# Will this change to a Trainium2 kernel pass its check?

The kernel runs 3 model parts in a row (loftr, wavlm, wan) on the 8 cores of one Trainium2 chip. It is written with Tile and Bass and kept as a source tree under src/, which a build step joins into one file. The check builds it, runs it in the instruction-level simulator with the race detector on, and compares the outputs with a reference. The source before the change passes.

## The change

~~~diff
--- a/src/schedule.py
+++ b/src/schedule.py
@@ -39,39 +39,38 @@
     with s.block(h, "stream_loftr_o", gate=l["l_got"]):
         loftr_front.later_loads(s, l, ins, ("o", "mup"))
     loftr.queries(h, k, l)
-    with h.section("small_wavlm", [s.late]):
-        wavlm_loads.small_loads(h, s.late, nc.scalar, k, w, ins)
     loftr.prefix(h, k, l)
     exchange.scatter(tc, (l["l_pab"][:, :], l["l_pre"][:, :]), pattern=exchange.ROWS)
     loftr.inside(h, k, l)
     wan.mem_columns(h, k, n)
-    with h.section("small_wan", [s.late]):
-        wan_loads.vector_rows(h, s.late, nc.scalar, k["rows2"], ins)
-    with s.block(h, "stream_wavlm", gate=l["l_pab"]):
+    with s.block(h, "stream_wavlm", gate=l["l_pab"], small=s.late):
         loftr_front.later_loads(s, l, ins, ("mdown",))
+        wavlm_loads.bias_loads(s.late, nc.sync, w, ins)
         wavlm_loads.loads(s, w, ins, ("k", "v", "q"))
+        wavlm_loads.small_loads(h, s.late, nc.sync, k, w, ins)
+        wan_loads.vector_rows(h, s.late, nc.sync, k["rows2"], ins)
         wan_loads.slot_columns(h, s, n, ins)
     loftr.closing(h, k, l, n)
     with s.block(h, "stream_wavlm_o"):
         wavlm_loads.loads(s, w, ins, ("o",))
-    wavlm.vector_table(h, k, w)
-    wan.cond(h, k, n)
     wavlm.project(h, s, k, w, l["l_y"], l["l_y"][:, :, 0:NA])
     exchange.gather(tc, (flat(w["w_kg"]), flat3(w["w_ks"])), (w["w_vg"][:, :, :], w["w_vs"][:, :]))
     loftr.rows_out(h, k, l)
-    wan.keep_warm(h, k, 14)
+    wavlm.vector_table(h, k, w)
+    wan.keep_warm(h, k, 10)
     exchange.quiet_gather(
         tc, n["n_kv2g"][:, :, :, :, :].rearrange("p t a r c -> p (t a) r c"), flat(n["n_kvs2"], "p t a c -> p (t a) c"),
         "R p j c -> S p j R c", w["w_vg"][:, :, :])
-    wavlm.attention(h, s, k, w, l["l_y"], l["l_y"][:, :, 0:NA])
+    wavlm.attention(h, k, w, l["l_y"], l["l_y"][:, :, 0:NA])
     with s.block(h, "stream_mod", gate=w["w_vg"], small=s.late):
         wavlm_loads.ffn_loads(s, w, ins)
         wan_loads.mod_columns(s, n, ins, 0)
         wan_loads.mod_columns(s, n, ins, 1)
         wan_loads.late_small(h, s.late, nc.sync, n, ins)
     exchange.gather(tc, *((flat(w[f"w_xg{c}"]), flat3(w[f"w_nb{c}"])) for c in range(2)))
+    wan.cond(h, k, n)
     wan.modulation(h, k, n)
-    wan.cross_keys(h, k, n)
+    wan.rope_tables(h, k, n)
     exchange.gather(tc, (n["n_modg"][:, :].rearrange("p (r c) -> p r c", r=8), n["n_msend"][:, :]), stream="mod")
     exchange.quiet_gather(tc, y0_all[:, :, :], l["l_ynat"][:, :], "R p f -> S R p f", w["w_xg1"][:, :, :, :])
     with s.block(h, "stream_slots", gate=w["w_xg1"]):
@@ -79,44 +78,47 @@
     wavlm.feed_forward(h, k, w)
     exchange.scatter(tc, *((flat(w[f"w_parts{c}"]), flat(w[f"w_part{c}"])) for c in range(2)))
     wan.spread(h, k, n)
-    wan.fold(h, n, range(0, 6))
+    wan.fold(h, n, range(0, 3))
     wan.keep_warm(h, k, 8)
     with s.block(h, "stream_o", gate=w["w_parts1"]):
-        wan_loads.square(s, n, ins, "o", range(0, 2))
+        wan_loads.square(s, n, ins, "cq", range(3, 4))
     wavlm.finish(h, k, w)
     wan.input_norm(h, k, n, w)
     exchange.gather(tc, (flat(n["n_ng"]), flat3(n["n_wn"])))
-    wan.rope_tables(h, k, n)
+    wan.fold(h, n, range(3, 6))
+    wan.keep_warm(h, k, 12)
     with s.block(h, "stream_cq", gate=n["n_ng"]):
-        wan_loads.square(s, n, ins, "cq", range(3, 4))
-        wan_loads.square(s, n, ins, "o", range(2, 3))
-    wan.keep_warm(h, k, 8)
+        wan_loads.square(s, n, ins, "o", range(0, 2))
     wan.queries_keys(h, k, n)
     exchange.gather(tc, (n["n_sg"][:, :], n["n_srow"][:, :]), pattern="R p f -> S (R p) f")
     wan.values_rope(h, k, n)
     wan.keep_warm(h, k, 6, bank=5)
     with s.block(h, "stream_co", gate=n["n_sg"]):
-        wan_loads.square(s, n, ins, "o", range(3, 4))
-        wan_loads.square(s, n, ins, "co", range(0, 2))
+        wan_loads.square(s, n, ins, "o", range(2, 4))
+        wan_loads.square(s, n, ins, "co", range(0, 3))
     wan.self_attention(h, k, n)
     exchange.scatter(tc, (flat(n["n_recv"]), flat(n["n_send"])))
-    wan.keep_warm(h, k, 10)
+    wan.normal_keys(h, k, n)
+    wan.turn_keys(h, k, n)
+    wan.keep_warm(h, k, 3)
     wan.zeros(h, n)
     wavlm.rows_out(h, k, w)
     with s.block(h, "stream_last", gate=n["n_recv"]):
-        wan_loads.square(s, n, ins, "co", range(2, 4))
+        wan_loads.square(s, n, ins, "co", range(3, 4))
     wan.token_stages(h, k, n, w)
     with s.block(h, "stream_ffn"):
         wan_loads.feed_forward(s, n, ins)
     exchange.gather(tc, *((flat(n[f"n_hg{c}"]), flat3(n[f"n_h3{c}"])) for c in range(4)))
     exchange.quiet_gather(tc, y1_all[:, :, :], w["w_ynat"][:, :], "R p f -> S R p f", n["n_hg3"][:, :, :, :])
+    y0 = outs[0]
+    gate = nc.sync.keepalive_nop([nc.sync.lower_ap(n["n_hg3"][:, :, :, :])])
+    with tc.issue_after(gate.ins):
+        nc.sync.dma_start(out=y0[0:512, :].rearrange("(r p) f -> r p f", p=NA), in_=y0_all[:, 0:NA, :])
+        nc.sync.dma_start(out=y0[512:640, :].rearrange("(r p) f -> r p f", p=NB), in_=y0_all[:, NA:, :])
+        nc.sync.dma_start(out=outs[1][:, :].rearrange("(r p) f -> r p f", p=NA), in_=y1_all[:, :, :])
     wan.keep_warm(h, k, 10)
     wan.feed_forward(h, k, n)
     exchange.scatter(tc, *((flat(n[f"n_parts{c}"]), flat(n[f"n_part{c}"])) for c in range(4)))
-    y0 = outs[0]
-    nc.scalar.dma_start(out=y0[0:512, :].rearrange("(r p) f -> r p f", p=NA), in_=y0_all[:, 0:NA, :])
-    nc.scalar.dma_start(out=y0[512:640, :].rearrange("(r p) f -> r p f", p=NB), in_=y0_all[:, NA:, :])
-    nc.scalar.dma_start(out=outs[1][:, :].rearrange("(r p) f -> r p f", p=NA), in_=y1_all[:, :, :])
     wan.finish(h, k, n)
     exchange.gather(tc, (n["n_yall"][:, :, :], n["n_ynat"][:, :]))
     for half in range(2):
--- a/src/wan/crosskv.py
+++ b/src/wan/crosskv.py
@@ -34,29 +34,26 @@
         lane, copy = (act, nc.scalar.copy) if tt else (dve, nc.vector.tensor_copy)
         lane.wait(h.pe, counts[tt])
         lane.holds(t["n_kvs2"], at=lane.up(copy(t["n_kvs2"][:, tt, :, :], bank[:, 0:384].rearrange("p (a c) -> p a c", a=2))))
-def keys(h, k, t, banks):
+def _rows(t, tt):
+    return t["n_kv2g"][:, tt, 0, :, :].rearrange("p r c -> p (r c)")
+def normal_keys(h, k, t):
+    nc, act, dve = h.nc, h.act, h.dve
+    vecs = k["vecs2"]
+    nc.vector.tensor_tensor(t["n_gg"][:, :], vecs[:, G_CQ : G_CQ + 12], vecs[:, G_CK : G_CK + 12], ALU.mult)
+    for tt in range(2):
+        act.then(nc.scalar.activation(t["n_junk"][:, :], _rows(t, tt), ACT.Square, accum_out=t["n_r2"][:, tt : tt + 1]))
+    dve.wait(act, norms.rsqrt(h, t["n_r2"][:, :], t["n_r2"][:, :], 1.0 / D, EPS))
+    for tt in range(2):
+        ins = nc.vector.tensor_scalar(_rows(t, tt), _rows(t, tt), t["n_r2"][:, tt : tt + 1], None, ALU.mult)
+    dve.up(ins)
+def turn_keys(h, k, t, banks):
     nc, pe, act, dve = h.nc, h.pe, h.act, h.dve
-    vecs = k["vecs2"]
-    dve.up(nc.vector.tensor_tensor(t["n_gg"][:, :], vecs[:, G_CQ : G_CQ + 12], vecs[:, G_CK : G_CK + 12], ALU.mult))
-    gains = dve.n
-    for tt in range(2):
-        src = t["n_kv2g"][:, tt, 0, :, :].rearrange("p r c -> p (r c)")
-        act.then(nc.scalar.activation(t["n_junk"][:, :], src, ACT.Square, accum_out=t["n_r2"][:, tt : tt + 1]))
-    scale = norms.rsqrt(h, t["n_r2"][:, :], t["n_r2"][:, :], 1.0 / D, EPS)
-    dve.wait(act, scale)
-    for tt in range(2):
-        src = t["n_kv2g"][:, tt, 0, :, :].rearrange("p r c -> p (r c)")
-        ins = nc.vector.tensor_scalar(src, src, t["n_r2"][:, tt : tt + 1], None, ALU.mult)
-    pe.wait(dve, dve.up(ins))
-    act.wait(dve, gains)
-    free = {}
-    for b in range(3):
-        bank = banks[b]
+    for b, bank in enumerate(banks):
         view = bank[:, :].bitcast(BF16)
         for i in range(4):
             head = b * 4 + i
             for tt in range(2):
-                src = t["n_kv2g"][:, tt, 0, :, :].rearrange("p r c -> p (r c)")[:, head * 128 : head * 128 + 128]
+                src = _rows(t, tt)[:, head * 128 : head * 128 + 128]
                 ins = nc.tensor.transpose(view[:, i * 256 + tt * 128 : i * 256 + tt * 128 + 128], src, k["ident"][:, :])
         turned = pe.up(ins)
         lane = act if b % 2 else dve
--- a/src/wan/layer.py
+++ b/src/wan/layer.py
@@ -26,12 +26,17 @@
         h.pe.holds(*_names(t, "mem", "memT"), k["ident"], *h.bank[0:3])
         h.act.holds(t["n_memT"], h.bank[1])
         h.dve.holds(t["n_memT"], h.bank[0], h.bank[2])
-def cross_keys(h, k, t):
-    with h.section("wan_keys"):
-        crosskv.keys(h, k, t, h.bank[0:3])
+def normal_keys(h, k, t):
+    with h.section("wan_normal_keys"):
+        crosskv.normal_keys(h, k, t)
+        h.act.holds(*_names(t, "kv2g", "junk", "r2"))
+        h.dve.holds(*_names(t, "kv2g", "gg", "r2"), k["vecs2"])
+def turn_keys(h, k, t):
+    with h.section("wan_turn_keys"):
+        crosskv.turn_keys(h, k, t, h.bank[0:3])
         h.pe.holds(t["n_kv2g"], k["ident"], *h.bank[0:3])
-        h.act.holds(*_names(t, "kv2g", "junk", "r2", "gg", "k2T"), *h.bank[0:3])
-        h.dve.holds(*_names(t, "kv2g", "gg", "r2", "k2T"), k["vecs2"], *h.bank[0:3])
+        h.act.holds(*_names(t, "gg", "k2T"), h.bank[1])
+        h.dve.holds(*_names(t, "gg", "k2T"), h.bank[0], h.bank[2])
 def spread(h, k, t):
     with h.section("wan_spread"):
         mod.slot_bias(h, k, t, h.bank[5], mod.spread(h, t))
--- a/src/wavlm/attend.py
+++ b/src/wavlm/attend.py
@@ -2,14 +2,15 @@
 from src.common import attend
 from src.wavlm.config import N
 BF16 = mybir.dt.bfloat16
-def window_attention(h, s, k, t):
+def window_attention(h, k, t):
     nc, pe, act, dve = h.nc, h.pe, h.act, h.dve
     first = (h.me(nc.tensor) // 4) * 4
-    window = h.me(nc.sync) // 4
+    mine = h.me(nc.gpsimd) // 4
     vg = t["w_vg"][:, :, :].rearrange("p (w a b) f -> p w a b f", w=2, a=2)
     for b in range(2):
-        s.v.up(nc.sync.dma_start(out=t["w_vn"][b * 64 : b * 64 + 64, :, :], in_=vg[:, window, :, b, :]), 16)
-    s.v.holds(t["w_vn"], t["w_vg"])
+        ins = nc.gpsimd.tensor_copy(t["w_vn"][b * 64 : b * 64 + 64, :, :], vg[:, mine, :, b, :])
+    values = h.pool.up(ins)
+    h.pool.holds(t["w_vn"], t["w_vg"], at=values)
     def score(pair, out):
         nc.tensor.matmul(out, lhsT=k["flip"][:, :], rhs=t["w_pos"][:, pair, :], start=True, stop=False, skip_group_check=True)
         return nc.tensor.matmul(
@@ -19,7 +20,7 @@
     done = attend.weights(
         h, k, score=score, banks=h.bank[0:3], p=t["w_p"], pT=t["w_pT"], neg=t["w_neg"], total=t["w_sum"], turn_banks=h.bank[3:5],
     )
-    pe.wait(s.v, s.v.n)
+    pe.wait(h.pool, values)
     for part in range(2):
         bank = h.bank[part]
         pe.wait(*done[part])
--- a/src/wavlm/layer.py
+++ b/src/wavlm/layer.py
@@ -21,10 +21,10 @@
         h.nc.gpsimd.memset(k["rows2"][:, :], 0.0)
         h.pool.up(h.nc.gpsimd.memset(t["w_qbd"][:, :, :, :], 0.0))
         h.pool.holds(t["w_qbd"], k["rows2"])
-def attention(h, s, k, t, src, view):
-    with h.section("wavlm_attend", [s.v]):
+def attention(h, k, t, src, view):
+    with h.section("wavlm_attend"):
         used = [*h.bank[0:5], *h.bank[6:8]]
-        attend.window_attention(h, s, k, t)
+        attend.window_attention(h, k, t)
         close.project(h, k, t, view)
         h.table(GELU)
         h.pe.holds(*_names(t, "kg", "qbd", "pos", "p", "vn", "pT", "mixT", "wo", "bias", "x1b", "sq"), *used)
--- a/src/wavlm/qkv.py
+++ b/src/wavlm/qkv.py
@@ -9,13 +9,15 @@
 def ffn_loads(s, t, ins):
     for name in ("up", "down"):
         s.halves(("w", name), t["w_w" + name], ins["wavlm_w_" + name], parts=1)
+def bias_loads(lane, engine, t, ins):
+    for i, b in enumerate(("b_q", "b_k", "b_v", "b_o", "b_down")):
+        if b != "b_v":
+            lane.up(engine.dma_start(out=t["w_bias"][:, i, :], in_=ins["wavlm_" + b].rearrange("(n p) -> n p", p=128)), 16)
+    lane.up(engine.dma_start(out=t["w_bv"][0:1, :], in_=ins["wavlm_b_v"].unsqueeze(0)), 16)
+    lane.holds(t["w_bias"], t["w_bv"])
 def small_loads(h, lane, engine, k, t, ins):
     def up(dst, src):
         lane.up(engine.dma_start(out=dst, in_=src), 16)
-    for i, b in enumerate(("b_q", "b_k", "b_v", "b_o", "b_down")):
-        if b != "b_v":
-            up(t["w_bias"][:, i, :], ins["wavlm_" + b].rearrange("(n p) -> n p", p=128))
-    up(t["w_bv"][0:1, :], ins["wavlm_b_v"].unsqueeze(0))
     me = h.me(engine)
     pos = ins["wavlm_pos_bias"]
     for hh in range(2):
@@ -24,7 +26,7 @@
     for name, row in (("g_a", 0), ("b_a", 6), ("g_m", 12), ("b_m", 18), ("b_up", 24)):
         vec = ins["wavlm_" + name].rearrange("(n p) -> n p", p=128)
         up(k["rows2"][row : row + vec.shape[0], :], vec)
-    lane.holds(t["w_bias"], t["w_pos"], t["w_bv"], k["rows2"])
+    lane.holds(t["w_pos"], k["rows2"])
 def project(h, s, k, t, x):
     nc, pe, act, dve = h.nc, h.pe, h.act, h.dve
     def product(bank, name, row):
~~~

## Review

The change moves small loads from the scalar queue to sync, splits cross keys in two sections, moves the w_vn copy to gpsimd and moves the y0 and y1 stores behind a gate. This call is to find out the old order of sections, stream blocks and exchanges in src/schedule.py, and which lanes and gates the blocks use.

~~~text
$ cat -n src/schedule.py | sed -n '1,80p'
1	from src.common import consts, exchange
2	from src.common.arena import Arena, BF16
3	from src.common.lanes import Hands, Lane
4	from src.common.stream import Stream
5	from src.loftr import front as loftr_front
6	from src.loftr import layer as loftr
7	from src.loftr import plan as loftr_plan
8	from src.loftr.config import NA, NB
9	from src.wan import layer as wan
10	from src.wan import loads as wan_loads
11	from src.wan import plan as wan_plan
12	from src.wavlm import layer as wavlm
13	from src.wavlm import plan as wavlm_plan
14	from src.wavlm import qkv as wavlm_loads
15	def flat(t, pattern="p a b c -> p a (b c)"):
16	    return t[:, :, :, :].rearrange(pattern)
17	def flat3(t):
18	    return t[:, :, :].rearrange("p a b -> p (a b)")
19	def run(tc, ins, outs):
20	    nc = tc.nc
21	    arena = Arena(nc)
22	    h = Hands(tc)
23	    s = Stream(tc)
24	    s.small, s.rows, s.late, s.v = (Lane(tc, None, n) for n in ("small", "rows", "late", "v"))
25	    k = arena.plan(consts.ROWS)
26	    l, w, n = arena.plan(loftr_plan.ROWS), arena.plan(wavlm_plan.ROWS), arena.plan(wan_plan.ROWS)
27	    ins = {name: v[:] for name, v in ins.items()}
28	    ins["table"] = nc.inline_tensor(consts.table_data(), name="table_in")[:, :]
29	    ins["percore"] = nc.inline_tensor(consts.per_core_data().reshape(8 * 128, consts.PER_CORE), name="percore_in")[:, :]
30	    y0_all = nc.dram_tensor("y0_all", [8, 80, 768], BF16)
31	    y1_all = nc.dram_tensor("y1_all", [8, 64, 768], BF16)
32	    loftr.opening(h, s, k, l, ins)
33	    with s.block(h, "stream_loftr", small=s.late):
34	        wan_loads.mem_rows(s, n, ins)
35	        wan_loads.cross_columns(s, n, ins)
36	        wan_loads.bias_rows(s.late, nc.sync, n, ins)
37	    wavlm.zeros(h, k, w)
38	    exchange.scatter(tc, (l["l_got"][:, :], l["l_send"][:, :]), pattern=exchange.ROWS)
39	    with s.block(h, "stream_loftr_o", gate=l["l_got"]):
40	        loftr_front.later_loads(s, l, ins, ("o", "mup"))
41	    loftr.queries(h, k, l)
42	    with h.section("small_wavlm", [s.late]):
43	        wavlm_loads.small_loads(h, s.late, nc.scalar, k, w, ins)
44	    loftr.prefix(h, k, l)
45	    exchange.scatter(tc, (l["l_pab"][:, :], l["l_pre"][:, :]), pattern=exchange.ROWS)
46	    loftr.inside(h, k, l)
47	    wan.mem_columns(h, k, n)
48	    with h.section("small_wan", [s.late]):
49	        wan_loads.vector_rows(h, s.late, nc.scalar, k["rows2"], ins)
50	    with s.block(h, "stream_wavlm", gate=l["l_pab"]):
51	        loftr_front.later_loads(s, l, ins, ("mdown",))
52	        wavlm_loads.loads(s, w, ins, ("k", "v", "q"))
53	        wan_loads.slot_columns(h, s, n, ins)
54	    loftr.closing(h, k, l, n)
55	    with s.block(h, "stream_wavlm_o"):
56	        wavlm_loads.loads(s, w, ins, ("o",))
57	    wavlm.vector_table(h, k, w)
58	    wan.cond(h, k, n)
59	    wavlm.project(h, s, k, w, l["l_y"], l["l_y"][:, :, 0:NA])
60	    exchange.gather(tc, (flat(w["w_kg"]), flat3(w["w_ks"])), (w["w_vg"][:, :, :], w["w_vs"][:, :]))
61	    loftr.rows_out(h, k, l)
62	    wan.keep_warm(h, k, 14)
63	    exchange.quiet_gather(
64	        tc, n["n_kv2g"][:, :, :, :, :].rearrange("p t a r c -> p (t a) r c"), flat(n["n_kvs2"], "p t a c -> p (t a) c"),
65	        "R p j c -> S p j R c", w["w_vg"][:, :, :])
66	    wavlm.attention(h, s, k, w, l["l_y"], l["l_y"][:, :, 0:NA])
67	    with s.block(h, "stream_mod", gate=w["w_vg"], small=s.late):
68	        wavlm_loads.ffn_loads(s, w, ins)
69	        wan_loads.mod_columns(s, n, ins, 0)
70	        wan_loads.mod_columns(s, n, ins, 1)
71	        wan_loads.late_small(h, s.late, nc.sync, n, ins)
72	    exchange.gather(tc, *((flat(w[f"w_xg{c}"]), flat3(w[f"w_nb{c}"])) for c in range(2)))
73	    wan.modulation(h, k, n)
74	    wan.cross_keys(h, k, n)
75	    exchange.gather(tc, (n["n_modg"][:, :].rearrange("p (r c) -> p r c", r=8), n["n_msend"][:, :]), stream="mod")
76	    exchange.quiet_gather(tc, y0_all[:, :, :], l["l_ynat"][:, :], "R p f -> S R p f", w["w_xg1"][:, :, :, :])
77	    with s.block(h, "stream_slots", gate=w["w_xg1"]):
78	        wan_loads.square(s, n, ins, "cq", range(0, 3))
79	    wavlm.feed_forward(h, k, w)
80	    exchange.scatter(tc, *((flat(w[f"w_parts{c}"]), flat(w[f"w_part{c}"])) for c in range(2)))
~~~

Lines 42 to 79 of src/schedule.py showed small_wavlm and small_wan as own sections on the scalar queue, ahead of stream_wavlm gated by l_pab. This call is to find out the rest of the old order from line 80 on.

~~~text
$ cat -n src/schedule.py | sed -n '80,124p'
80	    exchange.scatter(tc, *((flat(w[f"w_parts{c}"]), flat(w[f"w_part{c}"])) for c in range(2)))
81	    wan.spread(h, k, n)
82	    wan.fold(h, n, range(0, 6))
83	    wan.keep_warm(h, k, 8)
84	    with s.block(h, "stream_o", gate=w["w_parts1"]):
85	        wan_loads.square(s, n, ins, "o", range(0, 2))
86	    wavlm.finish(h, k, w)
87	    wan.input_norm(h, k, n, w)
88	    exchange.gather(tc, (flat(n["n_ng"]), flat3(n["n_wn"])))
89	    wan.rope_tables(h, k, n)
90	    with s.block(h, "stream_cq", gate=n["n_ng"]):
91	        wan_loads.square(s, n, ins, "cq", range(3, 4))
92	        wan_loads.square(s, n, ins, "o", range(2, 3))
93	    wan.keep_warm(h, k, 8)
94	    wan.queries_keys(h, k, n)
95	    exchange.gather(tc, (n["n_sg"][:, :], n["n_srow"][:, :]), pattern="R p f -> S (R p) f")
96	    wan.values_rope(h, k, n)
97	    wan.keep_warm(h, k, 6, bank=5)
98	    with s.block(h, "stream_co", gate=n["n_sg"]):
99	        wan_loads.square(s, n, ins, "o", range(3, 4))
100	        wan_loads.square(s, n, ins, "co", range(0, 2))
101	    wan.self_attention(h, k, n)
102	    exchange.scatter(tc, (flat(n["n_recv"]), flat(n["n_send"])))
103	    wan.keep_warm(h, k, 10)
104	    wan.zeros(h, n)
105	    wavlm.rows_out(h, k, w)
106	    with s.block(h, "stream_last", gate=n["n_recv"]):
107	        wan_loads.square(s, n, ins, "co", range(2, 4))
108	    wan.token_stages(h, k, n, w)
109	    with s.block(h, "stream_ffn"):
110	        wan_loads.feed_forward(s, n, ins)
111	    exchange.gather(tc, *((flat(n[f"n_hg{c}"]), flat3(n[f"n_h3{c}"])) for c in range(4)))
112	    exchange.quiet_gather(tc, y1_all[:, :, :], w["w_ynat"][:, :], "R p f -> S R p f", n["n_hg3"][:, :, :, :])
113	    wan.keep_warm(h, k, 10)
114	    wan.feed_forward(h, k, n)
115	    exchange.scatter(tc, *((flat(n[f"n_parts{c}"]), flat(n[f"n_part{c}"])) for c in range(4)))
116	    y0 = outs[0]
117	    nc.scalar.dma_start(out=y0[0:512, :].rearrange("(r p) f -> r p f", p=NA), in_=y0_all[:, 0:NA, :])
118	    nc.scalar.dma_start(out=y0[512:640, :].rearrange("(r p) f -> r p f", p=NB), in_=y0_all[:, NA:, :])
119	    nc.scalar.dma_start(out=outs[1][:, :].rearrange("(r p) f -> r p f", p=NA), in_=y1_all[:, :, :])
120	    wan.finish(h, k, n)
121	    exchange.gather(tc, (n["n_yall"][:, :, :], n["n_ynat"][:, :]))
122	    for half in range(2):
123	        dst = outs[2][:, half * 768 : half * 768 + 768].rearrange("(r p) f -> p r f", p=NA)
124	        (nc.sync, nc.scalar)[half].dma_start(out=dst, in_=n["n_yall"][half * 64 : half * 64 + 64, :, :])
~~~

The rest of the source must show the memory plan of the wan tiles. This call asks where src/wan/plan.py places n_kv2g, n_junk, n_r2, n_gg, n_k2T, n_sq and the square weights.

~~~text
$ cat -n src/wan/plan.py | sed -n '1,72p'
1	from src.common.arena import BF16, F32
2	ROWS = [
3	    ("n_wmod", [128, 12, 1152], BF16, "W1", 36864),
4	    *((f"n_wo{q}", [128, 3, 1536], BF16, "W1", 9216 * q) for q in range(4)),
5	    *((f"n_wcq{q}", [128, 3, 1536], BF16, "W1", 36864 + 9216 * q) for q in range(4)),
6	    *((f"n_wco{q}", [128, 3, 1536], BF16, "W2", 9216 * q) for q in range(4)),
7	    ("n_wup", [128, 12, 560], BF16, "W1", 0),
8	    ("n_wdown", [112, 5, 1536], BF16, "W1", 13440),
9	    *((f"n_hg{c}", [128, 8, 3, 64], BF16, "W1", 36864 + 3072 * c) for c in range(4)),
10	    *((f"n_part{c}", [128, 8, 3, 64], BF16, "W1", 49152 + 3072 * c) for c in range(4)),
11	    *((f"n_parts{c}", [128, 8, 3, 64], BF16, "W1", 61440 + 3072 * c) for c in range(4)),
12	    ("n_raw", [128, 12, 3, 256], BF16, "W1", 0),
13	    ("n_wckv", [128, 12, 384], BF16, "WM", 18432),
14	    ("n_wf", [128, 6, 6, 128], BF16, "WF", 0),
15	    ("n_mem", [128, 2, 1536], BF16, "W2", 36864),
16	    ("n_memT", [128, 12, 256], BF16, "W2", 27648),
17	    ("n_junk", [128, 1536], BF16, "W1", 66048),
18	    ("n_junk32", [128, 2, 3, 128], F32, "W2", 30720),
19	    ("n_kvs2", [128, 2, 2, 192], BF16, "AC", 31232),
20	    ("n_kv2g", [128, 2, 2, 8, 192], BF16, "WM", 0),
21	    ("n_k2T", [128, 12, 256], BF16, "WM", 12288),
22	    ("n_modg", [128, 72], F32, "CK", 15456),
23	    ("n_mods", [128, 72], F32, "CK", 15744),
24	    ("n_sc", [128, 12], BF16, "CK", 16032),
25	    ("n_mod0", [128, 12], BF16, "CK", 16064),
26	    ("n_bslot", [128, 8], F32, "CK", 16096),
27	    ("n_btmp", [128, 6], F32, "CK", 16320),
28	    ("n_msend", [128, 9], F32, "CK", 16160),
29	    ("n_gg", [128, 12], F32, "CK", 16224),
30	    ("n_r2", [128, 2], F32, "CK", 16288),
31	    ("n_bias", [12, 4, 128], BF16, "CK", 7264),
32	    ("n_bckv", [1, 384], BF16, "CK", 5152),
33	    ("n_wn", [128, 6, 64], BF16, "AC", 29888),
34	    ("n_ng", [128, 8, 6, 64], BF16, "W2", 18432),
35	    ("n_csn", [128, 12, 64], BF16, "W1", 64512),
36	    ("n_dup", [128, 12, 128], BF16, "W2", 24576),
37	    ("n_cs", [128, 2, 768], BF16, "WM", 24576),
38	    ("n_kq", [128, 1792], BF16, "AC", 0),
39	    ("n_rot", [128, 1792], BF16, "AC", 3584),
40	    ("n_sqr", [128, 2, 512], BF16, "AC", 7168),
41	    ("n_t1", [128, 2, 512], BF16, "AC", 9216),
42	    ("n_t2", [128, 2, 512], BF16, "AC", 33472),
43	    ("n_rk", [128, 512], F32, "AC", 11264),
44	    ("n_p", [128, 3, 512], BF16, "AC", 13312),
45	    ("n_v", [128, 4, 256], BF16, "AC", 16384),
46	    ("n_pT", [128, 4, 768], BF16, "WM", 18432),
47	    ("n_srow", [1, 1024], BF16, "AC", 25280),
48	    ("n_sg", [8, 1024], BF16, "AC", 31424),
49	    ("n_neg", [128, 6], F32, "AC", 23296),
50	    ("n_tot", [128, 6], F32, "AC", 23328),
51	    ("n_rq", [128, 6], F32, "AC", 23360),
52	    ("n_send", [128, 8, 2, 64], BF16, "AC", 18432),
53	    ("n_recv", [128, 8, 2, 64], BF16, "AC", 20480),
54	    ("n_mixB", [128, 4, 64], BF16, "AC", 22784),
55	    ("n_x2", [128, 12, 64], F32, "W2", 36864),
56	    ("n_x2b", [128, 12, 64], BF16, "W2", 39936),
57	    ("n_x3", [128, 12, 64], F32, "W2", 41472),
58	    ("n_x3b", [128, 12, 64], BF16, "W2", 44544),
59	    ("n_q2p", [128, 6, 4, 64], BF16, "AC", 0),
60	    ("n_p2", [128, 6, 256], BF16, "AC", 3072),
61	    ("n_pT2", [128, 12, 128], BF16, "AC", 6144),
62	    ("n_cmix", [128, 12, 64], BF16, "AC", 9216),
63	    ("n_c", [128, 12, 64], F32, "AC", 10752),
64	    ("n_sq", [128, 12, 64], BF16, "AC", 13824),
65	    ("n_n", [128, 12, 64], BF16, "AC", 15360),
66	    *((f"n_h3{c}", [128, 3, 64], BF16, "AC", 16896 + 384 * c) for c in range(4)),
67	    ("n_rs", [128, 64], F32, "AC", 22528),
68	    ("n_hid", [112, 5, 512], BF16, "WM", 18432),
69	    ("n_y", [128, 12, 64], BF16, "AC", 0),
70	    ("n_ynat", [128, 768], BF16, "AC", 3072),
71	    ("n_yall", [128, 8, 768], BF16, "WM", 0),
72	]
~~~

src/wan/plan.py places n_junk at W1 66048 and n_wcq3 at W1 64512, so the later normal_keys may write over cq weights already loaded in stream_o. Other candidates: n_cs and n_csn with the earlier rope_tables, late lane order, vector_table, the gpsimd copy and the y stores. Who reads and writes n_junk, n_wcq, n_cs, n_csn?

~~~text
$ grep -rnE 'junk|wcq|n_w\{|n_w"|n_cs|csn|"cs"|n_dup|"dup"' src
src/wan/tokens.py:10:    return lambda k: t[f"n_w{name}{k // 3}"][:, k % 3, :]
src/wan/tokens.py:47:    pe.holds(*(t[f"n_wcq{q}"] for q in range(4)), at=done[1])
src/wan/layer.py:33:        h.act.holds(*_names(t, "kv2g", "junk", "r2", "gg", "k2T"), *h.bank[0:3])
src/wan/layer.py:43:        h.act.holds(*_names(t, "raw", "mods", "junk32"))
src/wan/layer.py:44:        h.dve.holds(*_names(t, "raw", "mods", "wf", "junk32"))
src/wan/layer.py:48:        h.pe.holds(t["n_dup"], k["ident"], *h.bank[4:6])
src/wan/layer.py:49:        h.act.holds(t["n_cs"], h.bank[5])
src/wan/layer.py:50:        h.dve.holds(*_names(t, "csn", "dup", "cs"), h.bank[4])
src/wan/layer.py:73:        h.pool.holds(*_names(t, "kq", "cs", "t1"))
src/wan/layer.py:74:        h.dve.holds(*_names(t, "v", "cs", "t1", "t2", "rot"), *h.bank[0:4], *h.bank[6:8])
src/wan/crosskv.py:44:        act.then(nc.scalar.activation(t["n_junk"][:, :], src, ACT.Square, accum_out=t["n_r2"][:, tt : tt + 1]))
src/wan/rope.py:6:    out = t["n_dup"][:, :, :].rearrange("p a (i u) -> p a i u", u=2)
src/wan/rope.py:7:    dup = dve.up(nc.vector.tensor_copy(out, t["n_csn"][:, :, :].unsqueeze(3).to_broadcast([128, 12, 64, 2])))
src/wan/rope.py:12:            ins = nc.tensor.transpose(view[:, i * 128 : i * 128 + 128], t["n_dup"][:, b * 6 + i, :], k["ident"][:, :])
src/wan/rope.py:16:        lane.up(copy(t["n_cs"][:, b, :], view))
src/wan/rope.py:21:    cos, sin = (t["n_cs"][:, i, table : table + n] for i in (0, 1))
src/wan/plan.py:5:    *((f"n_wcq{q}", [128, 3, 1536], BF16, "W1", 36864 + 9216 * q) for q in range(4)),
src/wan/plan.py:17:    ("n_junk", [128, 1536], BF16, "W1", 66048),
src/wan/plan.py:18:    ("n_junk32", [128, 2, 3, 128], F32, "W2", 30720),
src/wan/plan.py:35:    ("n_csn", [128, 12, 64], BF16, "W1", 64512),
src/wan/plan.py:36:    ("n_dup", [128, 12, 128], BF16, "W2", 24576),
src/wan/plan.py:37:    ("n_cs", [128, 2, 768], BF16, "WM", 24576),
src/wan/mod.py:61:            tmp = t["n_junk32"][:, slot, :, :]
src/wan/loads.py:41:        s.load(t[f"n_w{name}{q}"][:, :, :], src[:, 3 * q : 3 * q + 3, :], t[f"n_w{name}{q}"])
src/wan/loads.py:55:        lane.up(engine.dma_start(out=t["n_csn"][:, i * 6 : i * 6 + 4, :], in_=src), 16)
src/wan/loads.py:56:        lane.up(engine.dma_start(out=t["n_csn"][:, i * 6 + 4 : i * 6 + 6, :], in_=src[:, bass.ds(half * 2, 2), :]), 16)
src/wan/loads.py:57:    lane.holds(t["n_bias"], t["n_csn"])
~~~

src/wan/plan.py imports from src/common/arena.py. This call asks how an arena row becomes a tensor, and where the zones named W1, WM, AC and the others start in SBUF.

~~~text
$ cat -n src/common/arena.py | sed -n '1,26p'
1	from concourse import mybir
2	BF16, F32 = mybir.dt.bfloat16, mybir.dt.float32
3	SIZES = dict(W1=73728, W2=46080, WM=27648, WF=9216, CK=16384, AC=38912)
4	def region_starts():
5	    at, out = 0, {}
6	    for name, size in SIZES.items():
7	        out[name] = at
8	        at += size
9	    return out, at
10	STARTS, TOTAL = region_starts()
11	class Arena:
12	    def __init__(self, nc):
13	        self.nc = nc
14	        self.base = -(-nc.sbuf_base // 32) * 32
15	        self.fence = nc.alloc_sbuf_tensor("arena", [128, TOTAL], mybir.dt.uint8, align_bytes=32)
16	        self.placed = {}
17	    def place(self, name, shape, dtype, region, offset=0):
18	        size = mybir.dt.size(dtype)
19	        for n in shape[1:]:
20	            size *= n
21	        assert offset % 32 == 0 and offset + size <= SIZES[region], (name, offset, size, region)
22	        t = self.nc.alloc_sbuf_tensor_at(name, list(shape), dtype, offset=self.base + STARTS[region] + offset)
23	        self.placed[name] = t
24	        return t
25	    def plan(self, rows):
26	        return {name: self.place(name, shape, dtype, region, offset) for name, shape, dtype, region, offset in rows}
~~~

The question where token_stages reads the cq weights is open. This call is to find out lines 1 to 75 of src/wan/tokens.py, and which tiles and banks they use.

~~~text
$ cat -n src/wan/tokens.py | sed -n '1,75p'
1	import math
2	from concourse import mybir
3	from src.common import attend, matmul, norms
4	from src.common.warm import filler
5	from src.wan.config import D, EPS, GATE1, KT, N, SCALE, SCALE2, SHIFT2
6	ALU, ACT = mybir.AluOpType, mybir.ActivationFunctionType
7	def tiles(bank, n=N):
8	    return bank[:, 0 : 6 * n].rearrange("p (k n) -> p k n", n=n)
9	def quarters(t, name):
10	    return lambda k: t[f"n_w{name}{k // 3}"][:, k % 3, :]
11	def gated(h, t, *, banks, done, gate, base, out):
12	    nc, dve = h.nc, h.dve
13	    counts = []
14	    for b, bank in enumerate(banks):
15	        cols = slice(6 * b, 6 * b + 6)
16	        dve.wait(h.pe, done[b])
17	        dve.then(nc.vector.tensor_tensor(
18	            t[out][:, cols, :], tiles(bank), t["n_mods"][:, gate + 6 * b : gate + 6 * b + 6].unsqueeze(2).to_broadcast([128, 6, N]), ALU.mult))
19	        counts.append(dve.up(nc.vector.tensor_tensor(t[out][:, cols, :], t[out][:, cols, :], base(b), ALU.add)))
20	    return counts
21	def halves(wait, counts):
22	    return [lambda c=c: wait(c) for c in counts]
23	def output(h, k, t, y):
24	    nc, pe, act, dve = h.nc, h.pe, h.act, h.dve
25	    recv = t["n_recv"]
26	    pairs = recv[:, :, :, :].rearrange("p (j e) a n -> p j e a n", e=2)
27	    mixB = dve.up(nc.vector.tensor_tensor(t["n_mixB"][:, :, :], pairs[:, :, 0, 1, :], pairs[:, :, 1, 1, :], ALU.add))
28	    def mix(head):
29	        j, i = divmod(head, 3)
30	        return t["n_mixB"][:, j, :] if i == 1 else recv[:, 2 * j + i // 2, 0, :]
31	    done = matmul.square(
32	        h, banks=h.bank[2:4], w=quarters(t, "o"), x=mix, bias=t["n_bias"][:, 0, :], pick=k["pick64"],
33	        ready=[lambda: pe.wait(dve, mixB), lambda: None])
34	    pe.holds(*(t[f"n_wo{q}"] for q in range(4)), t["n_recv"], at=done[1])
35	    x2 = gated(h, t, banks=h.bank[2:4], done=done, gate=GATE1, base=lambda b: y, out="n_x2")
36	    counts = []
37	    for b in range(2):
38	        act.wait(dve, x2[b])
39	        counts.append(act.up(nc.scalar.copy(t["n_x2b"][:, 6 * b : 6 * b + 6, :], t["n_x2"][:, 6 * b : 6 * b + 6, :])))
40	    return counts
41	def queries(h, k, t, x2b):
42	    nc, pe, act, dve = h.nc, h.pe, h.act, h.dve
43	    banks = h.bank[5:7]
44	    done = matmul.square(
45	        h, banks=banks, w=quarters(t, "cq"), x=t["n_x2b"], bias=t["n_bias"][:, 1, :], pick=k["pick64"],
46	        ready=halves(lambda c: pe.wait(act, c), x2b))
47	    pe.holds(*(t[f"n_wcq{q}"] for q in range(4)), at=done[1])
48	    total = h.bank[7][:, 0:N]
49	    for b, bank in enumerate(banks):
50	        act.wait(pe, done[b])
51	        sq = act.up(nc.scalar.activation(t["n_sq"][:, 6 * b : 6 * b + 6, :], tiles(bank), ACT.Square))
52	        pe.wait(act, sq)
53	        for i in range(6):
54	            kk = 6 * b + i
55	            ins = nc.tensor.matmul(total, lhsT=k["ones"][:, :], rhs=t["n_sq"][:, kk, :], start=kk == 0, stop=kk == KT - 1)
56	    act.wait(pe, pe.up(ins))
57	    scale = norms.rsqrt(h, t["n_rs"][:, :], total, 1.0 / D, EPS, factor=math.log(SCALE))
58	    dve.wait(act, scale)
59	    rs = t["n_rs"][:, :].unsqueeze(1).unsqueeze(1).to_broadcast([128, 3, 2, N])
60	    for b, bank in enumerate(banks):
61	        out = t["n_q2p"][:, 3 * b : 3 * b + 3, 0:4:3, :]
62	        ins = nc.vector.tensor_tensor(out, bank[:, 0:384].rearrange("p (a e n) -> p a e n", e=2, n=N), rs, ALU.mult)
63	    return dve.up(ins)
64	def cross(h, k, t, q):
65	    have = []
66	    nc, pe, act, dve = h.nc, h.pe, h.act, h.dve
67	    pe.wait(dve, q)
68	    def score(pair, out):
69	        for hh in range(2):
70	            ins = nc.tensor.matmul(
71	                out, lhsT=t["n_q2p"][:, pair, 2 * hh : 2 * hh + 2, :], rhs=t["n_k2T"][:, 2 * pair + hh, :],
72	                start=hh == 0, stop=hh == 1, skip_group_check=True,
73	            )
74	        return ins
75	    done = attend.weights(
~~~

This call is to find out lines 1 to 80 of src/wan/layer.py, with the holds of spread, rope_tables and self_attention.

~~~text
$ cat -n src/wan/layer.py | sed -n '1,80p'
1	from src.common import ffn
2	from src.common.lanes import GELU, LN_EXP
3	from src.common.warm import warm
4	from src.wan import close, crosskv, mod, qkv, rope, selfatt, tokens
5	from src.wan.config import B_UP, KA, KB, KT, QA, QB, UP_ROWS, UP_TILES
6	def _names(t, *ns):
7	    return [t["n_" + n] for n in ns]
8	def cond(h, k, t):
9	    with h.section("wan_cond"):
10	        mod.silu(h, k, t)
11	        h.table(LN_EXP)
12	        h.act.holds(t["n_mods"], k["vecs2"])
13	        h.dve.holds(*_names(t, "sc", "mods"), k["vecs2"])
14	def modulation(h, k, t):
15	    with h.section("wan_mod"):
16	        mod.columns(h, k, t, h.bank[7])
17	        h.pe.holds(*_names(t, "wmod", "sc"), h.bank[7])
18	        h.dve.holds(t["n_msend"], k["vecs2"], h.bank[7])
19	def keep_warm(h, k, count, bank=7):
20	    with h.section("warm"):
21	        warm(h, k, h.bank[bank], count)
22	        h.pe.holds(k["ident"], h.bank[bank])
23	def mem_columns(h, k, t):
24	    with h.section("wan_mem"):
25	        crosskv.turn_mem(h, k, t, h.bank[0:3])
26	        h.pe.holds(*_names(t, "mem", "memT"), k["ident"], *h.bank[0:3])
27	        h.act.holds(t["n_memT"], h.bank[1])
28	        h.dve.holds(t["n_memT"], h.bank[0], h.bank[2])
29	def cross_keys(h, k, t):
30	    with h.section("wan_keys"):
31	        crosskv.keys(h, k, t, h.bank[0:3])
32	        h.pe.holds(t["n_kv2g"], k["ident"], *h.bank[0:3])
33	        h.act.holds(*_names(t, "kv2g", "junk", "r2", "gg", "k2T"), *h.bank[0:3])
34	        h.dve.holds(*_names(t, "kv2g", "gg", "r2", "k2T"), k["vecs2"], *h.bank[0:3])
35	def spread(h, k, t):
36	    with h.section("wan_spread"):
37	        mod.slot_bias(h, k, t, h.bank[5], mod.spread(h, t))
38	        h.pe.holds(*_names(t, "raw", "mod0"), h.bank[5])
39	        h.dve.holds(*_names(t, "mod0", "modg", "mods", "bslot", "btmp"), k["vecs2"], k["percore"], h.bank[5])
40	def fold(h, t, rows):
41	    with h.section("wan_fold"):
42	        mod.fold(h, t, rows)
43	        h.act.holds(*_names(t, "raw", "mods", "junk32"))
44	        h.dve.holds(*_names(t, "raw", "mods", "wf", "junk32"))
45	def rope_tables(h, k, t):
46	    with h.section("wan_tables"):
47	        rope.tables(h, k, t, h.bank[4:6])
48	        h.pe.holds(t["n_dup"], k["ident"], *h.bank[4:6])
49	        h.act.holds(t["n_cs"], h.bank[5])
50	        h.dve.holds(*_names(t, "csn", "dup", "cs"), h.bank[4])
51	def input_norm(h, k, t, w):
52	    with h.section("wan_input"):
53	        close.input_norm(h, k, t, w, lambda i: None)
54	        h.pe.holds(w["w_y"], w["w_sq"], k["ones"], *h.bank[6:8])
55	        h.act.holds(w["w_c"], w["w_sq"], w["w_rs"], h.bank[7])
56	        h.dve.holds(w["w_y"], w["w_c"], w["w_rs"], t["n_wn"], *h.bank[6:8])
57	def queries_keys(h, k, t):
58	    with h.section("wan_qk"):
59	        qkv.project(h, k, t)
60	        h.pe.holds(*_names(t, "ng", "wf", "sqr"), k["cols"], *h.bank[0:6])
61	        h.act.holds(*_names(t, "sqr", "bslot"), *h.bank[0:6])
62	        h.dve.holds(*_names(t, "kq", "bslot"), k["vecs2"], *h.bank[0:6])
63	def values_rope(h, k, t):
64	    with h.section("wan_rope"):
65	        done = []
66	        for i, slot in enumerate((KA, KB, QA, QB)):
67	            done.append(rope.rotate(
68	                h, k, t, at=qkv.AT[slot], n=qkv.WIDTH[slot], bank=h.bank[i], buffer=i % 2, free=done[i - 2] if i > 1 else 0,
69	                table=512 if slot == QB else 0))
70	        qkv.values(h, t)
71	        h.pe.holds(*_names(t, "ng", "wf", "kq"), k["swap"], *h.bank[0:4], *h.bank[6:8])
72	        h.act.holds(t["n_v"], *h.bank[6:8])
73	        h.pool.holds(*_names(t, "kq", "cs", "t1"))
74	        h.dve.holds(*_names(t, "v", "cs", "t1", "t2", "rot"), *h.bank[0:4], *h.bank[6:8])
75	def self_attention(h, k, t):
76	    with h.section("wan_selfatt"):
77	        keys, rq = selfatt.scales(h, k, t)
78	        selfatt.attention(h, k, t, keys, rq)
79	        h.pe.holds(*_names(t, "sg", "rot", "p", "v", "pT"), k["ones"], k["ident"], *h.bank)
80	        h.act.holds(*_names(t, "rk", "rq", "p", "neg", "tot", "pT", "send", "bslot"), *h.bank)
~~~

src/wan/plan.py puts n_junk at W1 66048 to 69120 inside n_wcq3 at 64512 to 73728; src/wan/tokens.py lines 43 to 47 read n_wcq3 later. This call asks which wavlm tiles share bytes with n_cs, n_dup and co2, and the shape of w_vg.

~~~text
$ cat -n src/wavlm/plan.py | sed -n '1,38p'
1	from src.common.arena import BF16, F32
2	ROWS = [
3	    ("w_wk", [128, 6, 768], BF16, "W2", 0),
4	    ("w_wv", [128, 6, 768], BF16, "W2", 9216),
5	    ("w_wq", [128, 6, 768], BF16, "W2", 18432),
6	    ("w_wo", [128, 6, 768], BF16, "W2", 27648),
7	    ("w_wup", [128, 6, 384], BF16, "W2", 36864),
8	    ("w_wdown", [128, 3, 768], BF16, "W2", 41472),
9	    ("w_bias", [6, 5, 128], BF16, "CK", 10336),
10	    ("w_bv", [1, 768], BF16, "CK", 11616),
11	    ("w_mixT", [128, 6, 64], BF16, "CK", 13152),
12	    ("w_vs", [64, 768], BF16, "CK", 13920),
13	    ("w_pos", [128, 6, 256], BF16, "WF", 0),
14	    ("w_qbd", [128, 6, 2, 64], BF16, "WF", 3072),
15	    ("w_vn", [128, 2, 768], BF16, "WF", 4608),
16	    ("w_vg", [64, 8, 768], BF16, "AC", 0),
17	    ("w_kg", [128, 8, 6, 64], BF16, "AC", 12288),
18	    ("w_ks", [128, 6, 64], BF16, "AC", 18432),
19	    ("w_neg", [128, 6], F32, "AC", 19200),
20	    ("w_sum", [128, 6], F32, "AC", 19232),
21	    ("w_x1", [128, 6, 64], F32, "AC", 19456),
22	    ("w_x1b", [128, 6, 64], BF16, "AC", 20992),
23	    ("w_rs", [128, 64], F32, "AC", 21760),
24	    ("w_sq", [128, 6, 64], BF16, "AC", 22016),
25	    ("w_p", [128, 6, 256], BF16, "AC", 25280),
26	    ("w_pT", [128, 12, 128], BF16, "AC", 28352),
27	    ("w_c", [128, 6, 64], F32, "AC", 31424),
28	    ("w_n", [128, 6, 64], F32, "AC", 32960),
29	    *((f"w_nb{c}", [128, 3, 64], BF16, "AC", 34496 + 384 * c) for c in range(2)),
30	    ("w_hid", [128, 3, 512], BF16, "AC", 35264),
31	    *((f"w_xg{c}", [128, 8, 3, 64], BF16, "W2", 3072 * c) for c in range(2)),
32	    *((f"w_part{c}", [128, 8, 3, 64], BF16, "W2", 6144 + 3072 * c) for c in range(2)),
33	    *((f"w_parts{c}", [128, 8, 3, 64], BF16, "W2", 12288 + 3072 * c) for c in range(2)),
34	    ("w_x2", [128, 6, 64], F32, "AC", 25280),
35	    ("w_x2b", [128, 6, 64], BF16, "AC", 26816),
36	    ("w_y", [128, 6, 64], BF16, "AC", 27584),
37	    ("w_ynat", [64, 768], BF16, "AC", 28352),
38	]
~~~

The plans showed w_wq and n_wckv as earlier users of n_dup and n_cs bytes. src/common/arena.py line 22 places each tile with alloc_sbuf_tensor_at, so tiles may share bytes. This call asks where the simulator or Bass judges a read of bytes whose allocation another tensor has taken over.

~~~text
$ grep -rnE 'no longer (own|live|hold)|now (belongs|holds)|written (through|by|as) (another|a different)|other tensor|different tensor|dead tensor|uninitialized_read|overlap.kill|wrong_tensor|foreign' lib/concourse
(library or docs, not printed)
~~~

lib/concourse/bass_interp_rust.pyi lines 453 to 465 were named for check_uninitialized_reads; the hit says that it covers unwritten bytes and those of another tensor. This call asks what exactly counts as bytes of another tensor, and when the read is judged.

~~~text
$ cat -n lib/concourse/bass_interp_rust.pyi | sed -n '440,480p'
(library or docs, not printed)
~~~

The stub at lib/concourse/bass_interp_rust.pyi lines 461 to 465 describes a check, on by default, under which reading bytes that are unwritten or were last written through another tensor raises; it is meant to be switched off where a run does not test its data. The late-lane loads moved to stream_wavlm feed wavlm.project, attention and vector_table. This call asks what wavlm.project in src/wavlm/qkv.py reads and waits for, in particular whether it uses vecs2 before vector_table now.

~~~text
$ cat -n src/wavlm/qkv.py | sed -n '1,46p'
1	from concourse import bass, mybir
2	from src.common import matmul
3	from src.common.stream import weight_view
4	from src.wavlm.config import KT, N
5	ALU, ACT = mybir.AluOpType, mybir.ActivationFunctionType
6	def loads(s, t, ins, names):
7	    for name in names:
8	        s.halves(("w", name), t["w_w" + name], ins["wavlm_w_" + name], parts=1)
9	def ffn_loads(s, t, ins):
10	    for name in ("up", "down"):
11	        s.halves(("w", name), t["w_w" + name], ins["wavlm_w_" + name], parts=1)
12	def small_loads(h, lane, engine, k, t, ins):
13	    def up(dst, src):
14	        lane.up(engine.dma_start(out=dst, in_=src), 16)
15	    for i, b in enumerate(("b_q", "b_k", "b_v", "b_o", "b_down")):
16	        if b != "b_v":
17	            up(t["w_bias"][:, i, :], ins["wavlm_" + b].rearrange("(n p) -> n p", p=128))
18	    up(t["w_bv"][0:1, :], ins["wavlm_b_v"].unsqueeze(0))
19	    me = h.me(engine)
20	    pos = ins["wavlm_pos_bias"]
21	    for hh in range(2):
22	        src = bass.AP(pos.tensor, 448 - (me % 4) * 64 + hh * 1023, [[1, 64], [2046, 6], [1, 256]])
23	        up(t["w_pos"][hh * 64 : hh * 64 + 64, :, :], src)
24	    for name, row in (("g_a", 0), ("b_a", 6), ("g_m", 12), ("b_m", 18), ("b_up", 24)):
25	        vec = ins["wavlm_" + name].rearrange("(n p) -> n p", p=128)
26	        up(k["rows2"][row : row + vec.shape[0], :], vec)
27	    lane.holds(t["w_bias"], t["w_pos"], t["w_bv"], k["rows2"])
28	def project(h, s, k, t, x):
29	    nc, pe, act, dve = h.nc, h.pe, h.act, h.dve
30	    def product(bank, name, row):
31	        matmul.bias_cols(nc, bank[:, 0:384], t["w_bias"][:, row, :], k["pick64"], 6, N)
32	        done = pe.up(matmul.weight_cols(nc, bank, t["w_" + name], x, range(KT), 6, N))
33	        return done, bank[:, 0:384].rearrange("p (k n) -> p k n", n=N)
34	    done, view = product(h.bank[2], "wk", 1)
35	    act.wait(pe, done)
36	    act.holds(t["w_ks"], at=act.up(nc.scalar.copy(t["w_ks"][:, :, :], view)))
37	    done = pe.up(matmul.token_rows(nc, h.bank[3:5], x, t["w_wv"], t["w_bv"], k["ones"], KT, N, 384))
38	    dve.wait(pe, done)
39	    for part in range(2):
40	        ins = nc.vector.tensor_copy(t["w_vs"][:, part * 384 : part * 384 + 384], h.bank[3 + part][0:N, 0:384])
41	    dve.holds(t["w_vs"], at=dve.up(ins))
42	    done, view = product(h.bank[5], "wq", 0)
43	    act.wait(pe, done)
44	    act.up(nc.scalar.activation(t["w_qbd"][0:64, :, 0, :], view[0:64], ACT.Copy, scale=0.125))
45	    dve.wait(pe, done)
46	    dve.up(nc.vector.tensor_scalar(t["w_qbd"][64:128, :, 1, :], view[64:128], 0.125, None, ALU.mult))
~~~

This call asks whether matmul.square reads rows 9 to 11, so n_wcq3, over all columns.

~~~text
$ cat -n src/common/matmul.py | sed -n '1,48p'
1	from concourse import mybir
2	BF16 = mybir.dt.bfloat16
3	def bias_cols(nc, out, bias, pick, tiles, n, first=0):
4	    rows = bias.shape[0]
5	    return nc.tensor.matmul(
6	        out, lhsT=bias, rhs=pick[0:rows, first : first + tiles, 0:n], start=True, stop=False, skip_group_check=True
7	    )
8	def weight_cols(nc, bank, w, x, ks, tiles, n, first=0, wait=None, last=True):
9	    ins = None
10	    for t in range(tiles):
11	        for k in ks:
12	            if wait is not None:
13	                wait(t, k)
14	            ins = nc.tensor.matmul(
15	                bank[:, t * n : (t + 1) * n],
16	                lhsT=(w(k) if callable(w) else w[:, k, :])[:, (first + t) * 128 : (first + t + 1) * 128],
17	                rhs=x(k) if callable(x) else x[:, k, :],
18	                start=False,
19	                stop=last and k == ks[-1],
20	                skip_group_check=True,
21	            )
22	    return ins
23	def transposes(nc, outs, ins, identity):
24	    last = None
25	    for o, i in zip(outs, ins):
26	        last = nc.tensor.transpose(o, i, identity)
27	    return last
28	def token_rows(nc, banks, x, w, bias, ones, kt, n, width, wait=None):
29	    for i, bank in enumerate(banks):
30	        cols = slice(i * width, (i + 1) * width)
31	        out = bank[0:n, 0:width]
32	        nc.tensor.matmul(out, lhsT=ones[0:1, 0:n], rhs=bias[0:1, cols], start=True, stop=False)
33	        for k in range(kt):
34	            if wait is not None:
35	                wait(i, k)
36	            ins = nc.tensor.matmul(out, lhsT=x[:, k, 0:n], rhs=w[:, k, cols], start=False, stop=k == kt - 1)
37	    return ins
38	def square(h, *, banks, w, x, bias, pick, ready, n=64):
39	    counts = []
40	    for b, bank in enumerate(banks):
41	        bias_cols(h.nc, bank[:, 0 : 6 * n], bias, pick, 6, n, first=6 * b)
42	    for half in range(2):
43	        ready[half]()
44	        for b, bank in enumerate(banks):
45	            ins = weight_cols(h.nc, bank, w, x, range(6 * half, 6 * half + 6), 6, n, first=6 * b, last=half == 1)
46	            if half:
47	                counts.append(h.pe.up(ins))
48	    return counts
~~~

src/common/matmul.py lines 38 to 48 read rows 0 to 11 over both column halves, so n_wcq3 is read in full. Does the check meet the n_junk overwrite of n_wcq3?

## Verdict

1. The change loads cq part 3 in stream_o and runs normal_keys after self_attention; the old cross_keys ran before the load in stream_cq (src/schedule.py lines 74 and 91).
2. src/wan/plan.py places n_wcq3 at W1 36864 + 9216*3 = 64512, to 73728, and n_junk at 66048, to 66048 + 1536*2 = 69120. The Square in normal_keys writes n_junk over loaded weights: from byte 1536 of n_wcq3, the second half of its row 0 and the first half of its row 1.
3. No reload follows in the changed schedule. tokens.queries (src/wan/tokens.py lines 43 to 47) reads n_wcq3 through matmul.square, whose lines 42 to 45 take rows 0 to 11 and both column halves. Tile likely orders these accesses, so no race, but ordering restores no bytes.
4. lib/concourse/bass_interp_rust.pyi lines 461 to 465 describe the check that, on by default, makes a read of another tensor's bytes raise.
5. rope_tables: n_dup and n_cs share bytes with w_wq and n_wckv. w_wq is read in project (src/wavlm/qkv.py line 42), before the new place; where n_wckv is read was not looked up. n_csn ends at 66048 and is read before cq part 3 lands.
6. fold reads n_raw, W1 0 to 18432; o parts 0 and 1 now load after it. co part 2 covers n_ng, last held by values_rope before.
7. Open: partition shift of the gpsimd copy, late-lane counts, the y stores' gate on sync. All weigh less than step 3.

Forecast: bad read.

## The check

~~~text
tile_stack_loftr_wavlm_wan.py: 37 modules, 1911 lines
E   concourse.bass_interp.WorkerFailure: Worker process crashed during simulation: 1 (exit code 1), 2 (exit code 1), 3 (exit code 1), 4 (exit code 1), 5 (exit code 1), 6 (exit code 1), 7 (exit code 1), 8 (exit code 1)
E   Worker 1 raised RuntimeError: Attempt to read data for sbuf tensor timed_kernel/n_wcq3_192 (id: 105) accessed memory that's potentially conflicting with
E     - timed_kernel/n_junk_216 (debug: Some(OpDebugInfo(OpDebugInfoData { op_name: None, tensorizer_id: None, filename: Some("tile_stack_loftr_wavlm_wan.py"), lineno: Some(25), bass_funcname: Some("common_arena__Arena.place"), kernel_name: Some("test_tile_stack_loftr_wavlm_wan:timed_kernel"), 
E    [len(self.mem_ids) = 186]
E   caused by RuntimeError: in instruction I-2597: OpDebugInfo(OpDebugInfoData { op_name: None, tensorizer_id: None, filename: Some("tile_stack_loftr_wavlm_wan.py"), lineno: Some(222), bass_funcname: Some("common_matmul__weight_cols"), kernel_name: Some("test_tile_stack_loftr_wavlm_wan:timed_kernel"), 
E   (The other workers' errors are in this exception's `raised`, and on stderr.)
1 failed
~~~

## Finding the cause

The run named n_wcq3 read over bytes of n_junk, in weight_cols. WM 24576 to 27648, the place of n_cs, is 3072 bytes, the size of n_junk. This call asks where rope.rotate and rope.tables are called, and so where n_cs is last read.

~~~text
$ grep -rnE 'rotate|rope\.|tables\(|normal_keys|turn_keys|self_attention\(|"WM"' src
src/wan/layer.py:29:def normal_keys(h, k, t):
src/wan/layer.py:30:    with h.section("wan_normal_keys"):
src/wan/layer.py:31:        crosskv.normal_keys(h, k, t)
src/wan/layer.py:34:def turn_keys(h, k, t):
src/wan/layer.py:35:    with h.section("wan_turn_keys"):
src/wan/layer.py:36:        crosskv.turn_keys(h, k, t, h.bank[0:3])
src/wan/layer.py:50:def rope_tables(h, k, t):
src/wan/layer.py:52:        rope.tables(h, k, t, h.bank[4:6])
src/wan/layer.py:72:            done.append(rope.rotate(
src/wan/layer.py:80:def self_attention(h, k, t):
src/wan/crosskv.py:39:def normal_keys(h, k, t):
src/wan/crosskv.py:49:def turn_keys(h, k, t, banks):
src/wan/rope.py:4:def tables(h, k, t, banks):
src/wan/rope.py:17:def rotate(h, k, t, *, at, n, bank, buffer, free, table=0):
src/wan/plan.py:13:    ("n_wckv", [128, 12, 384], BF16, "WM", 18432),
src/wan/plan.py:20:    ("n_kv2g", [128, 2, 2, 8, 192], BF16, "WM", 0),
src/wan/plan.py:21:    ("n_k2T", [128, 12, 256], BF16, "WM", 12288),
src/wan/plan.py:37:    ("n_cs", [128, 2, 768], BF16, "WM", 24576),
src/wan/plan.py:46:    ("n_pT", [128, 4, 768], BF16, "WM", 18432),
src/wan/plan.py:68:    ("n_hid", [112, 5, 512], BF16, "WM", 18432),
src/wan/plan.py:71:    ("n_yall", [128, 8, 768], BF16, "WM", 0),
src/schedule.py:73:    wan.rope_tables(h, k, n)
src/schedule.py:99:    wan.self_attention(h, k, n)
src/schedule.py:101:    wan.normal_keys(h, k, n)
src/schedule.py:102:    wan.turn_keys(h, k, n)
src/loftr/plan.py:22:    ("l_qa", [128, 12, 128], BF16, "WM", 0),
src/loftr/plan.py:23:    ("l_qb", [128, 12, 128], BF16, "WM", 3072),
src/loftr/plan.py:30:    ("l_sm", [80, 12, 128], BF16, "WM", 6144),
~~~

Whether each failing worker named the same pair is open. This call asks which tensors the conflict and uninitialized messages of the changed kernel name in check.log.

~~~text
$ grep -rnE 'Attempt to read|uninitialized|n_junk' check.log
33:RuntimeError: Attempt to read data for sbuf tensor timed_kernel/n_wcq3_192 (id: 105) accessed memory that's potentially conflicting with
53:RuntimeError: Attempt to read data for sbuf tensor timed_kernel/n_wcq3_192 (id: 105) accessed memory that's potentially conflicting with
73:RuntimeError: Attempt to read data for sbuf tensor timed_kernel/n_wcq3_192 (id: 105) accessed memory that's potentially conflicting with
93:RuntimeError: Attempt to read data for sbuf tensor timed_kernel/n_wcq3_192 (id: 105) accessed memory that's potentially conflicting with
113:RuntimeError: Attempt to read data for sbuf tensor timed_kernel/n_wcq3_192 (id: 105) accessed memory that's potentially conflicting with
133:RuntimeError: Attempt to read data for sbuf tensor timed_kernel/n_wcq3_192 (id: 105) accessed memory that's potentially conflicting with
153:RuntimeError: Attempt to read data for sbuf tensor timed_kernel/n_wcq3_192 (id: 105) accessed memory that's potentially conflicting with
173:RuntimeError: Attempt to read data for sbuf tensor timed_kernel/n_wcq3_192 (id: 105) accessed memory that's potentially conflicting with
190:E   Worker 1 raised RuntimeError: Attempt to read data for sbuf tensor timed_kernel/n_wcq3_192 (id: 105) accessed memory that's potentially conflicting with
191:E     - timed_kernel/n_junk_216 (debug: Some(OpDebugInfo(OpDebugInfoData { op_name: None, tensorizer_id: None, filename: Some("tile_stack_loftr_wavlm_wan.py"), lineno: Some(25), bass_funcname: Some("common_arena__Arena.place"), kernel_name: Some("test_tile_stack_loftr_wavlm_wan:ti
~~~

A move of n_junk must not meet another user of WM above 24576 in the constants. This call asks which rows src/common/consts.py places, in which region and at which offset.

~~~text
$ grep -rnE '\("[a-z0-9_]+", \[|"CK"|ROWS' src/common/consts.py
8:ROWS = [
9:    ("ident", [128, 128], BF16, "CK", 0),
10:    ("flip", [128, 128], BF16, "CK", 256),
11:    ("swap", [128, 128], BF16, "CK", 512),
12:    ("ones", [128, 128], BF16, "CK", 768),
13:    ("causal", [80, 80], BF16, "CK", 1024),
14:    ("pick80", [12, 12, 80], BF16, "CK", 1184),
15:    ("pick64", [12, 12, 64], BF16, "CK", 3104),
16:    ("earlier", [128, 128], BF16, "CK", 4640),
17:    ("every", [128, 128], BF16, "CK", 4896),
18:    ("percore", [128, PER_CORE], F32, "CK", 6688),
19:    ("cols", [128, 4], BF16, "CK", 16128),
20:    ("vecs", [128, 24], F32, "CK", 6752),
21:    ("vecs2", [128, 104], F32, "CK", 6848),
22:    ("rows2", [128, 128], BF16, "WF", 7680),
23:    ("eye", [128, 128], F32, "AC", 0),
24:    ("table", [128, TABLE - 128], F32, "AC", 20864),
~~~

The hits in check.log name n_wcq3 in eight lines from 33 to 173; n_junk shows only in line 191, under worker 1. src/common/consts.py places no row in WM, and rope.rotate is called in values_rope, src/wan/layer.py line 72. Does n_junk at WM 24576 cure the bad read?

The message names a read of n_wcq3 over bytes last written as n_junk, in weight_cols. src/wan/plan.py puts n_wcq3 at W1 36864 + 9216*3 = 64512 and n_junk at 66048, 1536 bytes inside it. The change now loads cq part 3 in stream_o and calls normal_keys at src/schedule.py line 101, after self_attention, so the Square writes n_junk over loaded weights that tokens.queries reads later. Before the change cross_keys ran ahead of that load. n_cs at WM 24576 has 2*768*2 = 3072 bytes, the size of n_junk, 1536*2 = 3072. values_rope reads it last, ahead of normal_keys; n_pT and n_hid start at 18432 and end at 24576 and 23552. n_k2T ends at 18432. No tile of the later sections holds those bytes.

~~~diff
--- a/src/wan/plan.py
+++ b/src/wan/plan.py
@@ -14,7 +14,7 @@
     ("n_wf", [128, 6, 6, 128], BF16, "WF", 0),
     ("n_mem", [128, 2, 1536], BF16, "W2", 36864),
     ("n_memT", [128, 12, 256], BF16, "W2", 27648),
-    ("n_junk", [128, 1536], BF16, "W1", 66048),
+    ("n_junk", [128, 1536], BF16, "WM", 24576),
     ("n_junk32", [128, 2, 3, 128], F32, "W2", 30720),
     ("n_kvs2", [128, 2, 2, 192], BF16, "AC", 31232),
     ("n_kv2g", [128, 2, 2, 8, 192], BF16, "WM", 0),
~~~

The build will likely order the n_junk write behind the last n_cs read in values_rope, the read of n_wcq3 finds its own bytes, and the check passes. The parts of the run behind tokens.queries, with the gated y0 and y1 stores, have not been seen.

~~~text
tile_stack_loftr_wavlm_wan.py: 37 modules, 1911 lines
Relative error of output 0 in the simulator: 3.018e-03
Relative error of output 1 in the simulator: 8.436e-03
Relative error of output 2 in the simulator: 8.074e-03
1 passed
~~~

## Why

In src/wan/plan.py, n_wcq3 lay at W1 64512 to 73728 and n_junk at 66048 to 69120, inside it. The change put the load of cq part 3 in stream_o and normal_keys after self_attention in src/schedule.py. The Square in src/wan/crosskv.py then wrote n_junk over loaded weights, and the matmuls of tokens.queries read them through n_wcq3. In the run of the changed kernel, worker 1 raised on that read in weight_cols, naming n_wcq3 and n_junk. With n_junk alone moved to WM 24576, the bytes of n_cs, the check passed. In these versions the scratch n_junk held where its write came in a section ahead of the load of n_wcq3, or where it lay on other bytes, and failed where it shared bytes and its write came between that load and the read.

Read before the verdict: src/schedule.py:1-80, src/schedule.py:80-124, src/wan/plan.py:1-72, src/common/arena.py:1-26, src/wan/tokens.py:1-75, src/wan/layer.py:1-80, src/wavlm/plan.py:1-38, lib/concourse/bass_interp_rust.pyi:440-480, src/wavlm/qkv.py:1-46, src/common/matmul.py:1-48.
